# Will this change to a Trainium2 kernel pass its check?

The kernel runs 4 model parts in a row (falcon, t5enc, olmo, t5dec) on the 8 cores of one Trainium2 chip. It is written with Tile and Bass and kept as a source tree under src/, which a build step joins into one file. The check builds it, runs it in the instruction-level simulator with the race detector on, and compares the outputs with a reference. The source before the change passes.

## The change

~~~diff
--- a/src/common/exchange.py
+++ b/src/common/exchange.py
@@ -27,6 +27,7 @@
         self.slots, self.owed, self.groups, self.sent = {}, {}, {}, {}
     def close(self):
         if self.cc is not None:
+            self.settle_all()
             assert len(self.slots) == len(self.cc.sems) and not self.owed, (len(self.slots), list(self.owed))
             self.block.close()
             self.cc = None
--- a/src/falcon/stages.py
+++ b/src/falcon/stages.py
@@ -46,7 +46,6 @@
     plan_load_w_down(k, 3, k.up_read[3][0:1], 1.9)
     plan_load_w_down(k, 0, k.up_read[3][1:2], 2.0)
     k.planner.run()
-    k.ex.settle_all()
 def down_and_rows(k, guest):
     k.rows = [k.tile(f"rows{s}", [P, 8, DC], key="rows", plus=s * 8 * KB) for s in range(NS)]
     k.final = [k.tile(f"final{s}", [P, DC], key="mix_src", plus=s * KB) for s in range(NS - 1)]
@@ -61,6 +60,5 @@
             else:
                 plan_rows_to_rank0(k, s, lo, width, ready)
     k.planner.run()
-    k.ex.settle_all()
     k.prog.next_x = NextX([k.rows[i // 2][:, block(i % 2, 4), :].rearrange("p r f -> p (r f)") for i in range(6)])
 
--- a/src/olmo/spreads.py
+++ b/src/olmo/spreads.py
@@ -1,4 +1,4 @@
-from src.common.config import ALU, CW, F32, N_CORES, P
+from src.common.config import ACTF, CW, F32, N_CORES, P
 from src.common.constants import fill_below, zero_one
 from src.common.pe import accumulate, row_to_all
 from src.olmo.config import NT
@@ -27,7 +27,7 @@
     nc.scalar.copy(ang[:], ps[:])
     s.cs, s.sn = ang[:, :, 0, :], ang[:, :, 1, :]
     s.nsn = s.tile("nsn", [P, NT, 64])
-    nc.gpsimd.tensor_scalar(out=s.nsn[:], in0=s.sn, scalar1=-1.0, scalar2=None, op0=ALU.mult)
+    nc.scalar.activation(out=s.nsn[:], in_=s.sn, func=ACTF.Copy, scale=-1.0)
 def spread_gains(s):
     gb = s.tile("gb", [P, 3, CW])
     for n, js in ((0, slice(0, 2)), (1, slice(2, 3))):
--- a/src/olmo/stages.py
+++ b/src/olmo/stages.py
@@ -38,10 +38,9 @@
     s.y_own = [s.tile(f"y_own{i}", [P, YW], F32) for i in range(NT)]
     s.part_all0 = s.tile("part_all0", [P, N_CORES, CW])
     s.part_all1 = [s.tile(f"part_all1_{n}", [P, 512], key="part_all1", plus=n * KB) for n in range(4)]
-    s.ex.open(11, [s.ssq_all, *s.mix_all, *s.y_all, *s.y_own, s.part_all0, *s.part_all1])
+    s.ex.open(12, [s.ssq_all, *s.mix_all, *s.y_all, *s.y_own, s.part_all0, *s.part_all1])
 def queries_keys_values(s):
     start(s)
-    open_block(s)
     transpose_x(s, 0)
     q = [s.bank("q", [P, CW], n=0)]
     project(s, q[0], "w_q", 0, range(0, 8))
@@ -57,6 +56,7 @@
     for i in range(NT):
         rope_tables(s, i, "q", s.gq)
         rope_tables(s, i, "k", s.gk)
+    open_block(s)
     rotate(s, q[0], "q", 0, s.qr[0])
     q.append(s.bank("q", [P, CW], n=1))
     project(s, q[1], "w_q", 1)
@@ -148,14 +148,14 @@
     s.nc.scalar.preload_act_table_set("silu_and_others")
     finish_hidden(s, range(14, KD))
     for i in range(NT):
-        s.ex.broadcast("part0", s.y_own[i][:], s.ys[i][:], TOKENS)
+        s.ex.broadcast("part0", s.y_own[i][:], s.ys[i][:], TOKENS, group="parts")
 def down_and_rows(s):
     s.nc.scalar.preload_act_table_set("natural_log_exp_and_others")
     s.late = s.tile("late", [P, 4, CW], F32)
     part = lambda i, n: s.tile(f"part{i}_{n}", [P, 512], key="part", plus=(4 * i + n) * KB)
     s.part = [[part(i, n) for n in range(4)] for i in range(NT)]
     def send_part(n, name, cols=slice(0, 512)):
-        s.ex.broadcast(name, s.part_all1[n][:, cols], s.part[1][n][:, cols], TOKENS_STACKED)
+        s.ex.broadcast(name, s.part_all1[n][:, cols], s.part[1][n][:, cols], TOKENS_STACKED, group="parts")
     s.own_ss = {}
     down_late_last(s, 0, (0, 1, 2))
     for n in range(4):
@@ -163,7 +163,7 @@
             down(s, 0, n)
         for b in (2 * n, 2 * n + 1):
             src = s.part[0][n][:, (b - 2 * n) * CW : (b - 2 * n + 1) * CW]
-            s.ex.broadcast("part0", s.part_all0[b::8, :, :], src, TOKENS_BY_SENDER)
+            s.ex.broadcast("part0", s.part_all0[b::8, :, :], src, TOKENS_BY_SENDER, group="parts")
     s.ex.arrive("part0")
     for n in range(2):
         down(s, 1, n)
@@ -183,8 +183,6 @@
     rows0 = s.tile("rows0", [P, CW])
     norm_and_add(s, 0, rows0[:])
     own_sums(s, 1)
-    for n, c in ((1, 0), (2, 0), (3, 0), (3, CW)):
-        s.nc.gpsimd.memset(s.part[1][n][0:1, c : c + 1], 0.0)
     slots = s.mix_all[1][:].rearrange("p r h t -> p r (h t)")
     s.nc.gpsimd.memset(slots[0:1, 0, 0:1], 0.0)
     rows_to_all(s, rows0[:])
--- a/src/t5enc/ffn.py
+++ b/src/t5enc/ffn.py
@@ -70,7 +70,8 @@
         columns_to_all(e.ex, f"rows{i}", e.rows[i][:], src)
         own_tokens(e.ex, f"own{i}", e.own[:, i, :], src)
     else:
-        to_rank0(e.ex, {f"rows{i}": range(8)}, [(src, lambda rank: e.rows[i][:, rank, lo:hi])], wait=hi == CW)
+        piece = (src, lambda rank: e.rows[i][:, rank, lo:hi])
+        to_rank0(e.ex, {f"rows{i}": range(8)}, [piece], wait=hi == CW, group="rows")
 def store_out(e, i):
     if i < N_NEXT:
         e.ex.arrive(f"rows{i}", hold=True)
--- a/src/t5enc/stages.py
+++ b/src/t5enc/stages.py
@@ -45,7 +45,7 @@
         own_columns(e.nc.gpsimd, e.xs[:, i, :], e.x[i], e.prog.pid(e.nc.gpsimd))
 def attention(e):
     attention_tiles(e)
-    e.ex.open(30, [*e.mix, *e.xy, *e.ssq, e.own])
+    e.ex.open(31, [*e.mix, *e.xy, *e.ssq, e.own])
     attention_banks(e)
     e.ring = e.banks(RINGS["attention"])
     e.s = [e.bank("s", [P, 1024], n=n) for n in range(2)]
~~~

## Review

The diff moves settle_all into close, raises slot counts in two open calls, and adds group arguments to broadcasts. The first hunk lies in src/common/exchange.py. What do open, close, group and the slot bookkeeping do?

~~~text
$ cat -n src/common/exchange.py | sed -n '1,80p'
1	from contextlib import ExitStack
2	import concourse.bass as bass
3	from concourse import mybir
4	from src.common.config import CHIP, ENG, N_CORES
5	from src.common.routes import ARMS, address, mask_of, rank_of
6	BY_SENDER = dict(repeat="R p f -> S p R f")
7	ROWS = dict(repeat="R p f -> S (R p) f")
8	SPREAD = dict(repeat="R (i j) f -> S (R i) (j f)", sizes={"i": 16, "j": 8})
9	TOKENS = dict(rearrange="R (S t) c -> S (t R) c")
10	TOKENS_STACKED = dict(rearrange="R (S t) c -> S (R t) c")
11	TOKENS_BY_SENDER = dict(rearrange="R (S t) c -> S t R c")
12	OWN_SENDS = "own sends"
13	class Group:
14	    def __init__(self, slot):
15	        self.slot, self.due, self.sources = slot, dict.fromkeys(range(N_CORES), 0), {r: [] for r in range(N_CORES)}
16	class Exchange:
17	    def __init__(self, tc):
18	        self.tc, self.cc = tc, None
19	    def open(self, slots, landing, alternate=False):
20	        self.close()
21	        self.landing, self.block = [t[:] for t in landing], ExitStack()
22	        self.cc = self.block.enter_context(
23	            self.tc.collective(
24	                replica_groups=CHIP, sems=slots, shared_outs=self.landing, alternate_barrier_sems=alternate
25	            )
26	        )
27	        self.slots, self.owed, self.groups, self.sent = {}, {}, {}, {}
28	    def close(self):
29	        if self.cc is not None:
30	            assert len(self.slots) == len(self.cc.sems) and not self.owed, (len(self.slots), list(self.owed))
31	            self.block.close()
32	            self.cc = None
33	    def land(self, *tiles):
34	        self.landing.extend(t[:] for t in tiles)
35	    def slot(self, name):
36	        if name not in self.slots:
37	            assert len(self.slots) < len(self.cc.sems), f"{name}: the block has {len(self.slots)} semaphores"
38	            self.slots[name] = self.cc.sems[len(self.slots)]
39	        return self.slots[name]
40	    def _group(self, name):
41	        if name not in self.groups:
42	            self.groups[name] = Group(self.slot(("settled", name)))
43	        return self.groups[name]
44	    def _owe(self, name, rank, count, aps):
45	        counts, zones = self.owed.setdefault(name, (dict.fromkeys(range(N_CORES), 0), []))
46	        counts[rank] += count
47	        zones.extend(ap for ap in aps if not any(ap is one for one in zones))
48	    def broadcast(self, name, dst, src, pattern, group=None):
49	        one = group and self._group(group)
50	        count = self.cc.remote_dma_broadcast_einops(
51	            dst, src, remote_sem=self.slot(name), local_sem=one.slot if one else None, **pattern
52	        )
53	        trigger = self.cc.last_trigger.ins
54	        self.sent.setdefault(name, []).append(trigger)
55	        self.tc.add_to_no_dep_group(OWN_SENDS, trigger)
56	        for rank in range(N_CORES):
57	            self._owe(name, rank, count, [dst])
58	            if one:
59	                one.due[rank] += self.tc.nc.gpsimd.remote_dma_broadcast_local_sem_inc
60	                one.sources[rank].append(src)
61	    def send(self, plan, group=None, then=None, engines=(ENG.Pool,), forget=False):
62	        one, seen = group and self._group(group), set()
63	        steps = {rank: plan(rank) for rank in range(N_CORES)}
64	        for rank, sends in steps.items():
65	            for name, moves in sends:
66	                self.slot(name)
67	                for lanes, _, dsts in moves:
68	                    for to, dst in dsts:
69	                        self._owe(name, to, len(lanes), [dst])
70	        for arm in self.tc.SwitchCoreId(list(engines), n=ARMS):
71	            rank = rank_of(arm)
72	            for name, moves in steps[rank]:
73	                transfers, taken = [], 0
74	                for lanes, src, dsts in moves:
75	                    mask = mask_of(lanes)
76	                    assert not mask & taken, (name, rank, lanes)
77	                    taken |= mask
78	                    to = []
79	                    for core, dst in dsts:
80	                        rid, pnc = address(arm, core, mask)
~~~

Lines 28 to 32 and 40 to 60 of exchange.py show that close asserts the semaphore count and that a group allocates one extra slot and collects sources. They did not show settle or settle_all. What do the rest of send, arrive, settle and settle_all wait for?

~~~text
$ cat -n src/common/exchange.py | sed -n '80,150p'
80	                        rid, pnc = address(arm, core, mask)
81	                        to.append(bass.Dst(dst, rid=rid, pnc=pnc, write_sem=self.slot(name).sem))
82	                    transfers.append(bass.RemoteDMATransfer(dma_engine_mask=mask, srcs=[src], dsts=to))
83	                    if one and rank not in seen:
84	                        one.sources[rank].append(src)
85	                sent = self.cc.remote_dma_fused(transfers, local_sem=one.slot if one else None)
86	                if forget:
87	                    self.tc.declare_no_dep(sent.ins, group=OWN_SENDS, reason="no bytes in common with them")
88	                if one and rank not in seen:
89	                    one.due[rank] += taken.bit_count()
90	            seen.add(rank)
91	            if then:
92	                then(rank)
93	    def arrive(self, name, aps=None, hold=False):
94	        counts, zones = self.owed.pop(name)
95	        assert len(set(counts.values())) == 1, (name, counts)
96	        return self.cc.wait_inc(
97	            self.slot(name), counts[0], acquire=zones if aps is None else aps, block_collective=hold
98	        )
99	    def arrive_at(self, rank, name, aps):
100	        return self.cc.wait_inc(self.slot(name), self.owed[name][0][rank], acquire=aps)
101	    def forget_owed(self, names):
102	        for name in names:
103	            self.owed.pop(name, None)
104	    def exchange(self, name, dst, src, pattern, group=None):
105	        self.broadcast(name, dst, src, pattern, group)
106	        return self.arrive(name)
107	    def settle(self, name):
108	        group = self.groups[name]
109	        due, group.due = group.due, dict.fromkeys(range(N_CORES), 0)
110	        sources, group.sources = group.sources, {r: [] for r in range(N_CORES)}
111	        if len(set(due.values())) == 1:
112	            every = []
113	            for ap in (ap for r in range(N_CORES) for ap in sources[r]):
114	                if not any(ap is one for one in every):
115	                    every.append(ap)
116	            self._settled(group, due[0], every)
117	        elif any(due.values()):
118	            for arm in self.tc.SwitchCoreId([ENG.Pool], n=ARMS):
119	                self._settled(group, due[rank_of(arm)], sources[rank_of(arm)])
120	    def _settled(self, group, count, sources):
121	        if count:
122	            self.cc.wait_inc(group.slot, count, acquire_for_writing=sources, block_collective=True)
123	    def settle_all(self):
124	        for name in self.groups:
125	            self.settle(name)
126	    def forget(self, name, inst):
127	        for trigger in self.sent[name]:
128	            every = mybir.DependencyQuery.ANY_SYNC
129	            self.tc.declare_no_dep(inst.ins, trigger, query=every, reason="the arrivals cover this core's own block")
130	        return inst
131	    def forget_all(self, inst):
132	        self.tc.declare_no_dep(inst.ins, group=OWN_SENDS, reason="the arrivals cover this core's own block")
133	        return inst
~~~

The first lines of exchange.py show that settling is grouped by name, and the diff removes two settle_all calls in src/falcon/stages.py. Where in src/ are settle, settle_all, close, open and group used, so that each block's end and its settle point can be listed?

~~~text
$ grep -rnE 'settle|ex\.close\(|ex\.open\(|group=|\.land\(' src
src/common/handover.py:8:def columns_to_all(ex, name, x, src, group=None):
src/common/handover.py:10:def tokens_to_all(ex, name, x, src, group=None):
src/common/handover.py:25:def to_rank0(ex, sets, pieces, *, own=True, lanes=reach, wait=True, group=None, stores=None):
src/common/exchange.py:42:            self.groups[name] = Group(self.slot(("settled", name)))
src/common/exchange.py:48:    def broadcast(self, name, dst, src, pattern, group=None):
src/common/exchange.py:61:    def send(self, plan, group=None, then=None, engines=(ENG.Pool,), forget=False):
src/common/exchange.py:87:                    self.tc.declare_no_dep(sent.ins, group=OWN_SENDS, reason="no bytes in common with them")
src/common/exchange.py:104:    def exchange(self, name, dst, src, pattern, group=None):
src/common/exchange.py:107:    def settle(self, name):
src/common/exchange.py:116:            self._settled(group, due[0], every)
src/common/exchange.py:119:                self._settled(group, due[rank_of(arm)], sources[rank_of(arm)])
src/common/exchange.py:120:    def _settled(self, group, count, sources):
src/common/exchange.py:123:    def settle_all(self):
src/common/exchange.py:125:            self.settle(name)
src/common/exchange.py:132:        self.tc.declare_no_dep(inst.ins, group=OWN_SENDS, reason="the arrivals cover this core's own block")
src/common/planner.py:129:    def settle(self, name, group, sent, us, prio):
src/common/planner.py:131:        return self.op(name, {"pool": (0.1, self.scoped(name, lambda: self.ex.settle(group)))}, [a], prio)
src/t5dec/stages.py:41:    st.ex.open(21, [*st.arriving, *theirs, st.outg])
src/t5dec/stages.py:65:    st.ex.exchange("mix1", flat(st.mix1_all), flat(mix1), SPREAD, group="mix1")
src/t5dec/stages.py:69:    st.ex.settle("mix1")
src/t5dec/stages.py:81:    st.ex.settle("shared")
src/olmo/stages.py:41:    s.ex.open(11, [s.ssq_all, *s.mix_all, *s.y_all, *s.y_own, s.part_all0, *s.part_all1])
src/olmo/final.py:31:    s.ex.land(x)
src/falcon/stages.py:23:    k.ex.open(18, [k.h_mid, k.h_in, *k.mix_in, *k.h2, *k.st2])
src/falcon/stages.py:42:            after.append(k.settle(f"settle_h2_{s - 1}", "h2", k.h2_in[s - 1], 8.0, 8.5))
src/falcon/stages.py:49:    k.ex.settle_all()
src/falcon/stages.py:55:    k.ex.open(27, [*k.recv, *k.rows])
src/falcon/stages.py:64:    k.ex.settle_all()
src/falcon/down.py:65:        columns_to_all(k.ex, f"rows{s}", k.rows[s][:], k.final[s][:], group="rows")
src/falcon/down.py:80:    send = lambda: to_rank0(k.ex, {name: range(1, 8)}, [piece], own=False, lanes=lanes, group="rows")
src/falcon/ln1.py:102:        send = lambda: k.ex.exchange("ln1" + tag, into[:], own[:].rearrange("p d t -> p (d t)"), BY_SENDER, group=tag)
src/falcon/ln1.py:104:        k.x_read.append(k.settle(f"settle_{tag}", tag, self.share[tag], 22.0, 8.5))
src/t5enc/stages.py:48:    e.ex.open(30, [*e.mix, *e.xy, *e.ssq, e.own])
src/t5enc/stages.py:111:            e.ex.land(e.mix[i])
src/t5enc/ffn.py:51:    e.ex.land(land)
src/t5enc/ffn.py:68:        e.ex.land(e.rows[i])
~~~

Lines 123 to 125 settle every group; lines 120 to 122 make a settle with a count due wait on local completion and acquire the sources for writing. In the olmo, falcon and t5enc stage files the moved settle runs wherever close is reached with a block open. In which order do the stages run, and who calls close or builds the Exchange?

~~~text
$ grep -rnE 'Exchange\(|\.close\(\)|open_block|down_and_rows|queries_keys_values|attention\(e|def attention_tiles|attention_tiles\(|stage\(|release|free\(' src
src/schedule.py:10:    ("falcon", falcon.down_and_rows, ("t5enc", t5enc.plan_early)),
src/schedule.py:16:    ("olmo", olmo.queries_keys_values),
src/schedule.py:21:    ("olmo", olmo.down_and_rows),
src/schedule.py:32:                stage(layers[name], *(partial(work, layers[guest]) for guest, work in guests))
src/common/exchange.py:20:        self.close()
src/common/exchange.py:31:            self.block.close()
src/common/program.py:13:        self.stream, self.exchange, self.relay = Stream(tc), Exchange(tc), Relay(tc)
src/common/program.py:30:        prog.exchange.close()
src/t5dec/stages.py:32:def open_block(st):
src/t5dec/stages.py:64:    open_block(st)
src/olmo/stages.py:34:def open_block(s):
src/olmo/stages.py:42:def queries_keys_values(s):
src/olmo/stages.py:44:    open_block(s)
src/olmo/stages.py:152:def down_and_rows(s):
src/falcon/stages.py:50:def down_and_rows(k, guest):
src/t5enc/stages.py:46:def attention(e):
src/t5enc/stages.py:47:    attention_tiles(e)
src/t5enc/plan.py:91:def attention_tiles(e):
~~~

One Exchange is made in src/common/program.py:13, and lines 8 to 32 of src/schedule.py hold the stage order; falcon.down_and_rows carries a t5enc guest at line 10. Which stages run between falcon.down_and_rows and the next open, and between olmo.down_and_rows and the end?

~~~text
$ cat -n src/schedule.py | sed -n '1,36p'
1	from functools import partial
2	from src.common.program import program
3	from src.falcon import stages as falcon
4	from src.olmo import stages as olmo
5	from src.t5dec import stages as t5dec
6	from src.t5enc import stages as t5enc
7	LAYERS = {"falcon": falcon.Falcon, "t5enc": t5enc.Encoder, "olmo": olmo.Decoder, "t5dec": t5dec.CrossDecoder}
8	STAGES = (
9	    ("falcon", falcon.up_to_hidden),
10	    ("falcon", falcon.down_and_rows, ("t5enc", t5enc.plan_early)),
11	    ("t5enc", t5enc.start),
12	    ("t5enc", t5enc.attention),
13	    ("t5enc", t5enc.hidden),
14	    ("olmo", olmo.early),
15	    ("t5enc", t5enc.rows),
16	    ("olmo", olmo.queries_keys_values),
17	    ("olmo", olmo.attention),
18	    ("olmo", olmo.output_projection),
19	    ("t5dec", t5dec.early),
20	    ("olmo", olmo.hidden),
21	    ("olmo", olmo.down_and_rows),
22	    ("t5dec", t5dec.early_rest),
23	    ("t5dec", t5dec.self_attention),
24	    ("t5dec", t5dec.cross),
25	    ("t5dec", t5dec.feed_forward),
26	)
27	def run_layers(tc, ins, outs):
28	    with program(tc, ins, outs) as prog:
29	        layers = {name: layer(prog) for name, layer in LAYERS.items()}
30	        for name, stage, *guests in STAGES:
31	            with tc.nc.named_scope(stage.__name__):
32	                stage(layers[name], *(partial(work, layers[guest]) for guest, work in guests))
33	    for layer in layers.values():
34	        layer.plan.check()
~~~

Lines 10 to 13 of src/schedule.py and t5enc/stages.py:47-48 show that t5enc.start and attention_tiles now precede the settle of falcon's rows, and the diff shows that olmo's rope work precedes the settle of t5enc's rows. In src/falcon/stages.py, which tiles, groups and placements stand around the two removed settle_all calls?

~~~text
$ cat -n src/falcon/stages.py | sed -n '18,66p'
18	    k.h_mid = k.tile("h_mid", [P, 8, KD // 4 * P], key="h", plus=8 * KB)
19	    k.h_in = k.tile("h_in", [P, 8, KD // 2 * P])
20	    k.mix_in = [k.tile(f"mix_in{s}", [P, 8, 2, P], key="mix_in", plus=s * 4 * KB) for s in range(NS)]
21	    k.h2 = [k.tile(f"h2_{s}", [P, 4, 4, P], key="h2", plus=s * 4 * KB) for s in range(NS)]
22	    k.st2 = [k.tile(f"st2_{s}", [P, 4, 6], F32) for s in range(NS)]
23	    k.ex.open(18, [k.h_mid, k.h_in, *k.mix_in, *k.h2, *k.st2])
24	    plan_constants(k)
25	    plan_zero_scores(k)
26	    plan_ln1_qkv(k)
27	    plan_loads_o(k)
28	    k.junk = [(k.tile(f"junk{n}", [P, 512], key="junk", plus=n * KB), None) for n in range(2)]
29	    mix_src = [k.tile(f"mix_src{s}", [P, 2, 2, P], key="mix_src", plus=s * KB) for s in range(NS)]
30	    mixed = [plan_attention(k, j, mix_src[j // 2]) for j in range(NB)]
31	    sent = [plan_exchange_mix(k, s, mix_src[s], mixed[2 * s : 2 * s + 2]) for s in range(NS)]
32	    stats = [plan_o_proj(k, s, sent[s]) for s in range(NS)]
33	    k.h2_in = [plan_ln2(k, s, stats[s]) for s in range(NS)]
34	    qkv = lambda b: [k.k_done[b], k.q_done[b], k.v_done[b], k.v_done[b + 1]]
35	    plan_load_w_up(k, 0, k.x_read, 1.3, pace=k.k_done[4])
36	    plan_load_w_up(k, 2, [*k.x2_ready, k.x_done[1]], 1.4, pace=k.k_done[4])
37	    plan_load_w_up(k, 3, qkv(0) + qkv(2), 1.5, pace=k.k_done[4])
38	    plan_load_w_up(k, 1, qkv(4) + qkv(6), 1.6)
39	    for s in range(NS):
40	        after = [k.last_exp]
41	        if s:
42	            after.append(k.settle(f"settle_h2_{s - 1}", "h2", k.h2_in[s - 1], 8.0, 8.5))
43	        plan_up(k, s, [k.h2_in[s], k.o_done[2]], after)
44	    plan_load_w_down(k, 1, qkv(6), 1.7, pace=k.hid_ready[1][1])
45	    plan_load_w_down(k, 2, mixed, 1.8)
46	    plan_load_w_down(k, 3, k.up_read[3][0:1], 1.9)
47	    plan_load_w_down(k, 0, k.up_read[3][1:2], 2.0)
48	    k.planner.run()
49	    k.ex.settle_all()
50	def down_and_rows(k, guest):
51	    k.rows = [k.tile(f"rows{s}", [P, 8, DC], key="rows", plus=s * 8 * KB) for s in range(NS)]
52	    k.final = [k.tile(f"final{s}", [P, DC], key="mix_src", plus=s * KB) for s in range(NS - 1)]
53	    k.final.append(k.rows[NS - 1][:, 0, :])
54	    k.recv = [k.tile(f"recv{s}", [P, 3, DC], key="recv", plus=s * 3 * KB) for s in range(NS)]
55	    k.ex.open(27, [*k.recv, *k.rows])
56	    guest(k, k.up_read[NS - 1][3])
57	    for s in range(NS):
58	        for lo, width, ready in plan_down(k, s):
59	            if s < NS - 1:
60	                plan_rows_to_all(k, s, ready)
61	            else:
62	                plan_rows_to_rank0(k, s, lo, width, ready)
63	    k.planner.run()
64	    k.ex.settle_all()
65	    k.prog.next_x = NextX([k.rows[i // 2][:, block(i % 2, 4), :].rearrange("p r f -> p (r f)") for i in range(6)])
~~~

Lines 51 to 55 of src/falcon/stages.py place rows and final before the open that now settles the first block, and line 64's settle of final, at mix_src, moves to t5enc's open. Hazards: new tiles over unsettled sources of h2, of final, and of t5enc's last rows or olmo's parts. Which keys, tiles and offsets does falcon's plan give?

~~~text
$ grep -rnE 'mix_src|rows|"h2|final|part|late|"xq|"xs|sum|own|qkv_bias|"ang|cos|group|"h"|KB|Region|place|at\(' src/falcon/plan.py
2:from src.common.config import KB
5:    x_late=0,
10:    mix_src=88,
13:    w_down1=124, w_down2=140, recv=156, part=168, rest=181,
17:    fixed = {name: at * KB for name, at in SBUF.items()}
18:    return Plan({**fixed, "rows": X_AT["t5enc"]}, [(189 * KB, 204 * KB)])
~~~

Line 10 of src/falcon/plan.py puts mix_src at 88 KB, so falcon's final0 to final2 (stages.py:52) start there, one KB apart. Line 18 puts rows at the t5enc x address. Which tiles does src/t5enc/plan.py put across 88 KB and over the x address?

~~~text
$ cat -n src/t5enc/plan.py | sed -n '6,85p'
6	    DH, FC, HEADS, NB, NF, NT, N_HID, N_NEXT, N_OUT, N_PB, N_PT, N_SN, N_XY, SSQ_GROUPS, STRIP, T,
7	)
8	SBUF = dict(
9	    w_g=0,
10	    strips=20,
11	    w_u=56,
12	    w_o=76, qt=84, kt=87,
13	    w_k=92, w_q=100, w_v=108,
14	    xt=116,
15	    w_d=164,
16	)
17	MIX = 92 * KB
18	HID = (116 * KB, 126 * KB, 92 * KB, 102 * KB)
19	XYRAW = 136 * KB
20	SN = X_AT["olmo"]
21	PB = SN + N_SN * T * 4
22	PT = PB + N_PB * T * 2
23	BANKS = dict(pt=(0, 1), o=2, s=(4, 6))
24	RINGS = dict(start=(4, 5, 2, 3, 0, 1, 6, 7), attention=(3,), hand_over=(4, 5, 6, 7, 3), ffn=range(8))
25	def plan():
26	    fixed = {name: at * KB for name, at in SBUF.items()}
27	    for i in range(6):
28	        fixed |= {f"xy{i}": X_AT["t5enc"] + 4 * KB * i, f"mix{i}": MIX + 4 * KB * i, f"rows{i}": SN + 4 * KB * i}
29	        fixed[f"hid_all{i}"] = HID[i % N_HID]
30	    fixed |= {f"sn{n}": SN + T * 4 * n for n in range(N_SN)}
31	    fixed |= {f"pb{n}": PB + T * 2 * n for n in range(N_PB)}
32	    fixed |= {f"pt{n}": PT + T * 2 * n for n in range(N_PT)}
33	    fixed |= {"junk": PT, "xyraw": XYRAW}
34	    at = 20 * KB
35	    for names, size in (
36	        (("gu0", "gu1", "gu2"), 4 * P), (("gl0", "gl1", "gl2"), 2 * P), (("rb2_0", "rb2_1"), 4 * P),
37	        (("hid0", "hid1", "hid2"), 10 * P), (("sst0", "sst1"), 512),
38	        ([f"outp{n}" for n in range(N_OUT)], 2 * CW),
39	    ):
40	        for name in names:
41	            fixed[name], at = at, at + size
42	    fixed |= {"g_a": 204 * KB, "own": X_AT["olmo own"]}
43	    rest = [(204 * KB + 32, 204 * KB + 896), (184 * KB, 189 * KB), (90 * KB, 92 * KB)]
44	    return Plan(fixed, [(189 * KB, 204 * KB), *rest], BANKS)
45	def plan_first_loads(e, host, after):
46	    halves = e.filled_parts("w_k", 2, [P, 8, CW], lambda n: by_rows(e.ins["w_k"])[:, block(n, 8), :], "w_k")
47	    g_a = e.filled("g_a", [P, KD], e.ins["g_a"][:].rearrange("(p j) -> p j", p=P))
48	    w_q, w_v = (e.filled(name, [P, KD, CW], by_rows(e.ins[name])) for name in ("w_q", "w_v"))
49	    e.w_k, e.g_a, e.w_q, e.w_v = [one.tile for one in halves], g_a.tile, w_q.tile, w_v.tile
50	    order = dict(w_k0=(0.5, halves[0]), w_k1=(0.5, halves[1]), g_a=(0.01, g_a), w_q=(1.0, w_q), w_v=(1.0, w_v))
51	    return {
52	        name: host.load(f"t5enc.{name}", mbytes, [one], [after], prio=55) for name, (mbytes, one) in order.items()
53	    }
54	def weight(e, which, k, cols):
55	    return e.w_k[k // 8][:, k % 8, cols] if which == "w_k" else {"w_q": e.w_q, "w_v": e.w_v}[which][:, k, cols]
56	def rest_loads(e):
57	    ins = e.ins
58	    strip = lambda h: bass.AP(ins["pos_bias"], h * NB, [[1, P], [1, STRIP]])
59	    loads = e.filled_parts("strip", HEADS, [P, STRIP], strip, "strips")
60	    e.bias = [one.tile for one in loads]
61	    e.g_m = e.tile("g_m", [P, 2])
62	    with e.nc.allow_non_contiguous_dma(reason="256 gains, 2 per partition"):
63	        e.stream.load([*loads, Load(e.g_m, ins["g_m"][:].rearrange("(m p) -> p m", p=P))])
64	    rows = ins["w_o"][:, :].rearrange("(r p j) n -> p r j n", p=P, j=2)
65	    loads = [e.filled("w_o", [P, KD, CW], rows, lambda t: t[:].rearrange("p (r j) n -> p r j n", j=2))]
66	    halves = lambda key, k, n, name: e.filled_parts(
67	        key, 2, [P, k, n], lambda half: by_blocks(ins[name][block(half, k * P), :]), key
68	    )
69	    w_g, w_u, w_d = halves("w_g", 8, FC, "w_gate"), halves("w_u", 8, FC, "w_up"), halves("w_d", 4 * NF, CW, "w_down")
70	    e.stream.load([*loads, w_g[0], w_u[0], w_g[1], w_u[1], *w_d])
71	    e.w_o = loads[0].tile
72	    e.w_g, e.w_u, e.w_d = ([one.tile for one in w] for w in (w_g, w_u, w_d))
73	def early_tiles(e):
74	    t = lambda name, shape, dtype=BF16: e.tile(name, [P, *shape], dtype)
75	    e.v, e.ssqcol, e.colf = t("v", [NT, HEADS, DH + 1]), e.tiles("ssqcol", 2, [P, 32]), t("colf", [32], F32)
76	    e.ssq = [t(f"ssq_in{n}", [8 * 32 * len(group)]) for n, group in enumerate(SSQ_GROUPS)]
77	    e.flip, e.g_af = t("flip", [P]), t("g_af", [KD], F32)
78	def start_tiles(e):
79	    t = lambda name, shape, dtype=BF16: e.tile(name, [P, *shape], dtype)
80	    e.x = e.prog.next_x.rows
81	    e.xt, e.junk = (e.tile(name, shape) for name, shape in (("xt", [P, KD, T]), ("junk", [P, D])))
82	    e.qt, e.kt = (e.tile(name, [P, 2, T]) for name in ("qt", "kt"))
83	    e.rb, e.xres, e.xs = t("rb", [T], F32), t("xres", [2, T]), t("xs", [NT, CW])
84	    e.mixq, e.mixt = e.tiles("mixq", 2, [P, CW]), e.tiles("mixt", 2, [P, 2 * P])
85	    e.xyp, e.sq = e.tiles("xyp", N_XY, [P, 2 * P]), e.tiles("sq", N_XY, [P, 2 * P])
~~~

Lines 12 and 82 of src/t5enc/plan.py put kt at 87 KB, made in start_tiles, and line 43 leaves 90 to 92 KB to other tiles: kt likely covers falcon's final0 and final1. For a source sent with a local semaphore, when does the library let another tile write its bytes, and what does acquire_for_writing do?

~~~text
$ grep -rnE 'acquire_for_writing|local_sem\b.*(read|source|src|wait|complet)|pending_(read|local)|never waited|not waited|unwaited|without (a )?wait' lib/concourse
(library or docs, not printed)
~~~

The grep pointed to lib/concourse/open_sends.py line 2, which mentions local_sem=, and to tile.py 733 to 801 on acquire_for_writing. Whether a source's bytes may pass to another tile before the wait was not shown. What does open_sends.py check?

~~~text
$ cat -n lib/concourse/open_sends.py | sed -n '1,64p'
(library or docs, not printed)
~~~

Lines 1 to 6 of open_sends.py did not answer about overwriting: they guard descriptor rings, not source bytes. The deciding case is kt at 87 KB (t5enc/plan.py:12, 82) against final0 at 88 KB, sent in group rows (falcon/down.py:65). How does src/common place a tile over an older one, and does the older tile stay accessible?

~~~text
$ grep -rnE 'def tile|def tiles|def check|tile_pool|\.tile\(|alloc|overlap|offset=|class Plan|def span|address=|over\b|self\.live|\bdead\b|\bowner|alias' src/common
src/common/arena.py:12:class Plan:
src/common/arena.py:17:    def check(self):
src/common/arena.py:42:    def tile(self, plan, name, shape, dtype=BF16, key=None, plus=0, bufs=1):
src/common/arena.py:46:        return self.sbuf.tile(list(shape), dtype, name=name, offset=at, bufs=bufs)
src/common/arena.py:49:        return self.psum.tile(list(shape), dtype, name=name, offset=BANK * index)
src/common/stream.py:20:        sems = lambda name, count: [tc.alloc_semaphore(f"{name}{n}") for n in range(count)]
src/common/order.py:15:        self.sems = {name: tc.alloc_semaphore(f"relay_{name}") for name in ("pe", "act", "dve", "mul")}
src/common/constants.py:17:        tile = self.arena.tile(self.plan, name, shape, **how)
src/common/exchange.py:129:            self.tc.declare_no_dep(inst.ins, trigger, query=every, reason="the arrivals cover this core's own block")
src/common/exchange.py:132:        self.tc.declare_no_dep(inst.ins, group=OWN_SENDS, reason="the arrivals cover this core's own block")
src/common/program.py:38:    def tile(self, name, shape, dtype=BF16, **how):
src/common/program.py:39:        self.t[name] = self.prog.arena.tile(self.plan, name, shape, dtype, **how)
src/common/program.py:41:    def tiles(self, name, count, shape, dtype=BF16, **how):
src/common/program.py:42:        return [self.tile(f"{name}{n}", shape, dtype, **how) for n in range(count)]
src/common/program.py:44:        tile = self.tile(name, shape, **how)
src/common/norms.py:12:    mean, out = layer.tile(f"{name}_ms", [p, n], F32), layer.tile(name, [p, n], F32)
src/common/planner.py:21:class Planner:
src/common/planner.py:97:class Planned(Layer):
~~~

src/common/arena.py:46 passes a fixed offset to the library's pool, so an older tile gives way by the pool's rule; those lines did not show whether it stays accessible. Does the library refuse, order or ignore an access to a tile, such as final0 named in the late settle, once kt has taken its bytes?

~~~text
$ grep -rnE 'overlap(s|ping|ped)?.*(tile|releas|offset)|releas(ed|e).*(overlap|access|offset|deadlock|later use|stale)|(access|use|read)[a-z]* .*releas|tile.*(evict|supersed|stale|overwritten)' lib/concourse/tile_rust.pyi
(nothing)
~~~

The stub file printed no rule on a tile touched after its bytes pass on, so that question stays open. The printed lines show kt made at 87 KB before the settle that names final0. Does the check refuse this as a cycle between kt's slot and final's late last use, report a race, or let it pass?

## Verdict

1. Settles move from falcon's stage ends into Exchange.close, reached from the next open (exchange.py:20). olmo's parts and t5enc's last rows gain groups, each adding one settled slot (exchange.py:42), matching the raised counts 12 and 31 unless another name changed.
2. Before, stages.py:64 waited for the sends from falcon's final tiles (down.py:65, group rows) before any later stage.
3. Now that wait comes at e.ex.open, t5enc/stages.py:48, after t5enc.start (schedule.py:11-12). _settled names the sources in acquire_for_writing (exchange.py:122), which makes it a last use of final0 to final2.
4. Weightiest risk: final0 lies at mix_src, 88 KB (falcon/plan.py:10, stages.py:52). kt lies at 87 KB (t5enc/plan.py:12) and is made in start_tiles (line 82); w_k follows at 92 KB, and kt likely runs past 88 KB. kt thus takes bytes of a tile whose last use is traced later. kt's slot likely waits for final0's release, which waits for a settle placed behind kt's own work: a cycle of slots. The library rule was not found, so a race or another refusal stays possible.
5. Open: final over mix_src before falcon's first close, the late olmo open_block over t5enc's row sources, and olmo's parts under t5dec tiles. Their deciding lines were not read.

Forecast: deadlock.

## The check

~~~text
tile_stack_falcon_t5_olmo_t5dec.py: 50 modules, 3223 lines
E   concourse.bass_interp.DeadlockException: Deadlock detected!
E   Tile w_u0_13724 (needed by I-24525, InstRemoteWaitInc from src/common/stream.py:49) is waiting for a slot of tag 'offset=57344 bytes=10240 bufs=1 align_bytes=32' of pool 'arena' (bufs=1); live tiles on the bytes of that tag's free slots: rows3_6787.
E   Tile kt_13677 (needed by I-13896, InstTensorTensor from src/common/norms.py:23) is waiting for a slot of tag 'offset=89088 bytes=3072 bufs=1 align_bytes=32' of pool 'arena' (bufs=1); live tiles on the bytes of that tag's free slots: final0_6788, final1_6789.
E   Tile ring_b1_13929 (needed by I-13930, InstMatmult from src/common/pe.py:5) is waiting for a slot of tag 'offset=2048 bytes=2048 bufs=1 align_bytes=32' of pool 'banks' (bufs=1); all of that tag's slots are held by ring_b1_13804.
E   If the tiles on a line above must be live at the same time, raise bufs= for their tag or give some of them another tag.
E   If tiles on the same bytes must be live at the same time, give one of them other bytes, for example with offset= or a larger ring window.
Core 0 deadlocked waiting for tile slot w_u0_13724 (space=SB, bytes=1310720, tag=Some("offset=57344 bytes=10240 bufs=1 align_bytes=32_arena_95")) in I-24525
Core 0 deadlocked waiting for tile slot kt_13677 (space=SB, bytes=393216, tag=Some("offset=89088 bytes=3072 bufs=1 align_bytes=32_arena_95")) in I-13896
Core 0 deadlocked waiting for tile slot ring_b1_13929 (space=PSUM, bytes=262144, tag=Some("offset=2048 bytes=2048 bufs=1 align_bytes=32_banks_98")) in I-13930
(cores stuck: [0]; every core's waits and its program are in check.log)
1 failed
~~~

## Finding the cause

The check answered with a deadlock: kt waits for the bytes of final0 and final1, and w_u0 at 57344 for rows3. Both name falcon sends whose settle moved. Which tile is sent from in t5enc's new rows group, whose settle is new and falls to olmo's open?

~~~text
$ cat -n src/t5enc/ffn.py | sed -n '40,90p'
40	            ffn_columns(e, i + 1)
41	    gated_section(
42	        e.relay, f"ffn{i}", done, NF, 3,
43	        products=lambda j: gate_up(e, i, j, banks[j]),
44	        scale=lambda j: scaled(e, i, e.gu[j % 3], banks[j]),
45	        activate=lambda j: gelu(e, e.gl[j % 3], e.gu[j % 3]),
46	        multiply=lambda j: multiplied(e, i, j, e.gl[j % 3], e.gu[j % 3]),
47	        between=between,
48	    )
49	def send_hid(e, i):
50	    land = e.hid_all[i] = e.tile(f"hid_all{i}", [P, 8, NF * P])
51	    e.ex.land(land)
52	    e.ex.broadcast(f"hid{i}", land[:], e.hid[i % 3][:], BY_SENDER)
53	    e.nc.gpsimd.nop()
54	    e.ex.forget(f"hid{i}", e.ex.arrive(f"hid{i}"))
55	def down(e, i, lo, hi):
56	    nc, bank, hid = e.nc, e.next_bank(), e.hid_all[i]
57	    residual = ((bank[:, block(m)], e.xyraw[:, m, block(i)]) for m in range(lo // P, hi // P))
58	    turns(nc, residual, e.const.ident[:], stop=False)
59	    pairs = ((hid[:, k // NF, block(k % NF)], e.w_d[k // 20][:, k % 20, lo:hi]) for k in range(8 * NF))
60	    forget = lambda inst: e.ex.forget(f"hid{i}", inst)
61	    accumulate(nc, bank[:, lo:hi], pairs, start=False, then=forget, skip_group_check=True)
62	    copy = nc.vector.tensor_copy if i == NT - 1 and hi == CW else nc.scalar.copy
63	    copy(e.outp[i % N_OUT][:, lo:hi], bank[:, lo:hi])
64	def send_out(e, i, lo, hi):
65	    src = e.outp[i % N_OUT][:, lo:hi]
66	    if lo == 0:
67	        e.rows[i] = e.tile(f"rows{i}", [P, 8, CW])
68	        e.ex.land(e.rows[i])
69	    if i < N_NEXT:
70	        columns_to_all(e.ex, f"rows{i}", e.rows[i][:], src)
71	        own_tokens(e.ex, f"own{i}", e.own[:, i, :], src)
72	    else:
73	        piece = (src, lambda rank: e.rows[i][:, rank, lo:hi])
74	        to_rank0(e.ex, {f"rows{i}": range(8)}, [piece], wait=hi == CW, group="rows")
75	def store_out(e, i):
76	    if i < N_NEXT:
77	        e.ex.arrive(f"rows{i}", hold=True)
78	    store_rows(e.tc, [(e.prog.outs[1][i * P : (i + 1) * P, :].rearrange("p (r c) -> p r c", r=8), e.rows[i][:])])
~~~

The failure puts kt on bytes of final0 and final1; the sends from final and rows3 start in the file of falcon's down stage, whose lines 65 and 80 were printed by the grep. Which tiles does each send there read?

~~~text
$ cat -n src/falcon/down.py | sed -n '55,90p'
55	    copied = k.op(f"{tag}.{i}.{lo}.copy", {"act": (act_us(width), lambda: None)}, [pe], 9, closes=[pe])
56	    arrived = _to_distance(k, s, i, cut, part, copied)
57	    add = lambda: k.nc.vector.tensor_tensor(rest[:, cut], rest[:, cut], k.recv[s][:, i - 1, cut], ALU.add)
58	    return k.op(f"{tag}.{i}.{lo}.add", {"dve": (dve_us(width), k.scoped(tag, add))}, [arrived, *so_far], 50 + s)
59	def _to_distance(k, s, i, cut, part, copied):
60	    name, engines = f"part{s}_{i}_{cut.start}", ALL_ENGINES if i == 1 else NEAR_ENGINES
61	    dst = k.recv[s][:, i - 1, cut]
62	    return k.exchange(name, to_distance(name, engines, i, part[:], dst), "down", [dst], [copied], 8, 3.0)
63	def plan_rows_to_all(k, s, ready):
64	    def send():
65	        columns_to_all(k.ex, f"rows{s}", k.rows[s][:], k.final[s][:], group="rows")
66	        k.ex.arrive(f"rows{s}")
67	    a = k.send(f"rows{s}", send, [ready], 5, 12.0)
68	    _plan_store(k, s, slice(0, DC), a)
69	def _plan_store(k, s, cut, arrived):
70	    pairs = []
71	    for g in range(2):
72	        dst = k.prog.outs[0][(2 * s + g) * P : (2 * s + g + 1) * P, :].rearrange("p (c n) -> p c n", n=DC)
73	        pairs.append((dst[:, :, cut], k.rows[s][:, 4 * g : 4 * g + 4, cut]))
74	    emit = k.scoped(f"store{s}", lambda: store_rows(k.tc, pairs))
75	    k.op(f"store{s}.{cut.start}", {"sp": (0.5, emit)}, [arrived], 60)
76	def plan_rows_to_rank0(k, s, lo, width, ready):
77	    name, cut = f"rows{s}.{lo}", slice(lo, lo + width)
78	    piece = (k.rows[s][:, 0, cut], lambda rank: k.rows[s][:, rank, cut])
79	    lanes = lanes_to_rank0(small=width <= P)
80	    send = lambda: to_rank0(k.ex, {name: range(1, 8)}, [piece], own=False, lanes=lanes, group="rows")
81	    _plan_store(k, s, cut, k.send(f"gather{s}.{lo}", send, [ready], 5, 4.0))
~~~

The open_block call in olmo now stands after rope_tables, so t5enc's rows settle later than olmo's first tiles. Which tiles does olmo's stage file make before open_block?

~~~text
$ cat -n src/olmo/stages.py | sed -n '14,74p'
14	from src.olmo.qkv import project, rope_tables, rotate, send_statistics, sum_squares, transpose_x
15	from src.olmo.spreads import gain_rows, make_constants, make_late_constants, spread_angles, spread_gains
16	class Decoder(Layer):
17	    def __init__(self, prog):
18	        super().__init__(prog, "olmo", plan())
19	def early(s):
20	    first_loads(s)
21	    make_constants(s)
22	    s.const.make("identf", "causal", "onesf")
23	def start(s):
24	    s.x, s.xown = s.prog.next_x.rows, s.prog.next_x.own
25	    s.nc.scalar.preload_act_table_set("natural_log_exp_and_others")
26	    s.xT = s.tile("xT", [P, KD, T])
27	    s.stat, s.rsc = s.tile("stat", [P, 4], F32), s.tile("rsc", [P, 4], F32)
28	    s.qT, s.kT = s.tile("qT", [P, H, T]), s.tile("kT", [P, H, T])
29	    s.v = [s.tile(f"v{i}", [P, CW]) for i in range(NT)]
30	    s.sm = [s.tile(f"sm{i}", [P, 8], F32) for i in range(NT)]
31	    s.sc, s.pr, s.pn, s.pts, s.x2ps, s.yn, s.gu, s.fs, s.gu_fresh = {}, {}, {}, {}, {}, {}, {}, {}, set()
32	    s.qr = [s.tile(f"qr{i}", [P, CW], F32) for i in range(NT)]
33	    s.kr = [s.tile(f"kr{i}", [P, CW], F32) for i in range(NT)]
34	def open_block(s):
35	    s.ssq_all = s.tile("ssq_all", [4 * N_CORES, P], F32)
36	    s.mix_all = [s.tile(f"mix_all{i}", [P, N_CORES, H, P]) for i in range(NT)]
37	    s.y_all = [s.tile(f"y_all{i}", [P, N_CORES, YW], F32) for i in range(NT)]
38	    s.y_own = [s.tile(f"y_own{i}", [P, YW], F32) for i in range(NT)]
39	    s.part_all0 = s.tile("part_all0", [P, N_CORES, CW])
40	    s.part_all1 = [s.tile(f"part_all1_{n}", [P, 512], key="part_all1", plus=n * KB) for n in range(4)]
41	    s.ex.open(12, [s.ssq_all, *s.mix_all, *s.y_all, *s.y_own, s.part_all0, *s.part_all1])
42	def queries_keys_values(s):
43	    start(s)
44	    transpose_x(s, 0)
45	    q = [s.bank("q", [P, CW], n=0)]
46	    project(s, q[0], "w_q", 0, range(0, 8))
47	    spread_angles(s)
48	    spread_gains(s)
49	    gain_rows(s)
50	    transpose_x(s, 1)
51	    v = s.vps = [s.bank("v", [P, CW], n=i) for i in range(NT)]
52	    ffn_tiles(s)
53	    load_wo(s)
54	    project(s, q[0], "w_q", 0, range(8, KD))
55	    sum_squares(s, q[0], 0, 0)
56	    for i in range(NT):
57	        rope_tables(s, i, "q", s.gq)
58	        rope_tables(s, i, "k", s.gk)
59	    open_block(s)
60	    rotate(s, q[0], "q", 0, s.qr[0])
61	    q.append(s.bank("q", [P, CW], n=1))
62	    project(s, q[1], "w_q", 1)
63	    sum_squares(s, q[1], 1, 0)
64	    rotate(s, q[1], "q", 1, s.qr[1])
65	    k = [s.bank("k", [P, CW], n=i) for i in range(NT)]
66	    project(s, k[0], "w_k", 0)
67	    sum_squares(s, k[0], 0, 1)
68	    rotate(s, k[0], "k", 0, s.kr[0])
69	    project(s, k[1], "w_k", 1)
70	    sum_squares(s, k[1], 1, 1)
71	    rotate(s, k[1], "k", 1, s.kr[1])
72	    project(s, v[0], "w_v", 0, range(0, 4))
73	    send_statistics(s)
74	    project(s, v[0], "w_v", 0, range(4, KD))
~~~

In this failure kt and w_u0, placed over unsettled falcon sources, stalled the build. Which fixed offsets does olmo's plan give, for comparison with the t5enc outp tiles laid in src/t5enc/plan.py lines 34 to 41?

~~~text
$ grep -rnE '[a-z_0-9]+=[0-9(]|KB|Plan\(|X_AT' src/olmo/plan.py
1:from src.common.arena import X_AT, Plan
2:from src.common.config import CW, D, KB, KD, P, block
7:    w_q0=32, w_q1=36, w_k0=40, w_k1=44, w_v0=48, w_v1=52, ang4=56, comb=57,
8:    prob0=32, prob1=33, qh0=35, kh0=35.5, qh1=36, kh1=36.5, wo=56,
9:    x2T=32, hT=40, part=44, yn0=44, yn1=48, late=56, sums=60,
10:    w_gate=64, w_up=96,
11:    mix_all1=132, part_all0=136,
12:    wd=148,
14:LANDING = dict(y_all0=4160, y_all1=4160, y_own0=544, y_own1=544, ssq_all=512, part_all1=4 * KB)
16:    xt=(4, 5, 6, 7), q=(0, 2), k=(1, 3), v=(4, 5), ang=3, gb=(1, 2), gm=7, st=6,
17:    tot=6, keys=(0, 4), queries=(1, 7), sc=((2, 3), (6, 0)), pt=((4, 1), (4, 5)), mx=((2, 3), (6, 7)),
18:    x2=((0, 1, 2, 3), (6, 7, 4, 5)), y=(4, 5), gu=range(8),
19:    dn=(((0,), (1,), (2,), (3,)), ((5,), (6,), (7, 2), (5, 3))),
20:    oss=(6, 0), ft=(7, 2), fo=1,
23:    fixed, at = {name: int(at * KB) for name, at in SBUF.items()}, 180 * KB
24:    fixed["mix_all0"] = X_AT["t5dec"]
27:    return Plan(fixed, [(8 * KB, 20 * KB), (at, 204 * KB + 896), (20 * KB, 31 * KB)], BANKS)
32:    loads.append(Load(s.gm8, ins["g_m2"].rearrange("(b c) -> b c", b=8)))
33:    angles = lambda m: ins[m].rearrange("(a b) e -> a b e", b=4)
37:        src = ins[m].rearrange("(h p k) n -> h p k n", p=P, k=8)
48:    views = [s.ins[m].rearrange("(r p i) n -> p r i n", p=P, i=2) for m in ("w_gate", "w_up")]
~~~

The olmo plan leaves 20 to 31 KB to unplaced tiles, so whether one covers t5enc's outp before open_block was not shown. The deadlock names falcon's final0, final1 and rows3, sent in group rows at lines 65 and 78 to 80 of down.py. Does settling that group at the end of falcon's stage let the kernel pass?

The scheduler says that kt (offset 89088, 3072 bytes) waits for the bytes of live final0 and final1, and w_u0 (offset 57344) for those of rows3. plan_rows_to_all sends final tiles and plan_rows_to_rank0 sends rows3[:, 0, cut], both in group rows (down.py:65, 78-80; falcon/stages.py:53). The settle names these sources as acquire_for_writing, so it is their last use. The change removed line 64's settle_all from src/falcon/stages.py; the settle then ran from close, at e.ex.open in t5enc's attention, after t5enc.start had traced accesses to kt. kt's slot waits for final0's release, which needs the settle, and the settle stands behind instructions that likely wait for kt.

~~~diff
--- a/src/falcon/stages.py
+++ b/src/falcon/stages.py
@@ -60,5 +60,6 @@
             else:
                 plan_rows_to_rank0(k, s, lo, width, ready)
     k.planner.run()
+    k.ex.settle_all()
     k.prog.next_x = NextX([k.rows[i // 2][:, block(i % 2, 4), :].rearrange("p r f -> p (r f)") for i in range(6)])
 
~~~

The kernel likely passes: falcon's final tiles and rows3 are released before t5enc.start makes kt, and close later finds nothing due for that group. If not, the next failure likely names a t5enc outp tile or an olmo part tile whose settle also waits for a later open.

~~~text
tile_stack_falcon_t5_olmo_t5dec.py: 50 modules, 3224 lines
Relative error of output 0 in the simulator: 4.741e-03
Relative error of output 1 in the simulator: 6.352e-03
Relative error of output 2 in the simulator: 7.200e-03
Relative error of output 3 in the simulator: 8.164e-03
1 passed
~~~

## Why

The change dropped the settle_all at the end of falcon's down_and_rows, so the settle of group rows moved into close, reached from e.ex.open in t5enc's attention, after t5enc.start. That settle names final0 to final2 and parts of rows3 in acquire_for_writing. At the build, Tile's scheduler reported kt (offset 89088) waiting for bytes on which final0 and final1 were live, and w_u0 (offset 57344) for those of rows3. Restoring that one call made the check pass, with falcon's other settle_all still removed. The runs do not isolate whether kt or w_u0 alone would have blocked, nor which instruction held the settle back. In these runs, settling falcon's group rows before t5enc.start held, and leaving it to attention's open, with kt over final0 and final1 and w_u0 over rows3, failed.

Read before the verdict: src/common/exchange.py:1-80, src/common/exchange.py:80-150, src/schedule.py:1-36, src/falcon/stages.py:18-66, src/t5enc/plan.py:6-85, lib/concourse/open_sends.py:1-64.
